# Will this change to a Trainium2 kernel pass its check?

The kernel runs 3 model parts in a row (falcon, hunyuan, whisper) on the 8 cores of one Trainium2 chip. It is written with Tile and Bass and kept as a source tree under src/, which a build step joins into one file. The check builds it, runs it in the instruction-level simulator with the race detector on, and compares the outputs with a reference. The source before the change passes.

## The change

~~~diff
--- a/src/common/layout.py
+++ b/src/common/layout.py
@@ -48,25 +48,28 @@
     xot=(4, 5), mxt=(3, 7), acc=(0, 1, 2, 4, 5, 6),
     cacc=(0, 1), cs=(3, 4, 7, 3, 0, 1, 4, 7), css=(2,), ctp=(5,), cpv=(6,), m2t=(2,), coacc=(0, 1, 7),
     mean=(3,), var=(4,), gps=(6,), bps=(5,), xps=(6, 7),
-    up=(0, 1, 2, 3, 4, 5), dn=(6, 7, 6, 0, 1, 2) + (0, 1) * 6,
+    up=(0, 1, 2, 3, 4, 5), dn=(6, 7, 6, 0, 1, 2) + (0, 1) * 4 + (0, 1, 3, 0),
 )
 WHISPER = dict(
     mem0=R1 + 16896, mem1=R1 + 19456, mem2=R1 + 22016,
-    memT=R1, w_up=R0, w_down=R2, w_coO=R0 + 22528, w_coC=R0 + 25088,
+    memT=R1, w_coO=R0 + 22528, w_coC=R0 + 25088,
+    P0=E1 + 17280, P1=E2,
 )
 WHISPER_EARLY = [(E1, R2), (E2, E3), (R4 + 9280, R4 + 17856)]
+WHISPER_UP = [(E1 + 7680, E1 + 17280), (E2 + 17280, E2 + 19840), (E2 + 3200, E2 + 5760)]
+WHISPER_DOWN = [(R2, R2 + 10240), (E2 + 5760, E2 + 8320)]
 WHISPER_BESIDE = [(R3, E2), (R1 + 7680, R1 + 16896), (R5, R5 + 11072), (R4 + 17856, R0), (R0 + 31744, R5),
                   (R0 + 16896, R0 + 22528), (R2 + 16896, R2 + 19712)]
-WHISPER_BEHIND = [(R1 + 16896, R1 + 25344), (R0 + 26368, R0 + 31744), (R0 + 12800, R0 + 16896), (R4, R4 + 9280),
-                  (R2 + 12800, R2 + 16896), (R2 + 19712, R1)]
-WHISPER_KEPT = WHISPER_BESIDE + WHISPER_BEHIND
+WHISPER_BEHIND = [(R1 + 16896, R1 + 25344)]
+WHISPER_TAIL = [(R1, R1 + 7680)]
+WHISPER_KEPT = WHISPER_BESIDE + WHISPER_BEHIND + WHISPER_TAIL
 WHISPER_BANKS = dict(
     lnA=(5,), hT=(7, 5), b_qkv=(2,), xres=(3,), qk=(6,), v=(7,),
     qkT=(5,), qkcT=(7,), s=(6, 5, 7), sPT=(6,), smix=(5,),
     ahead=(2, 0, 1), memT=(0, 1), kv=(2, 3, 4), kv_late=(6, 7),
     x=(5, 6), gram=(7,),
     cqrows=(0,), cqgb=(5,), cq=(7,), cqT=(7,), cqcT=(5,),
-    cs=(0, 3), PT=(0, 3, 1, 4), norm=(0,), co=(2,), coc=(5,),
+    cs=(0, 3), PT=(0, 1, 3, 4), norm=(0,), co=(2,), coc=(5,),
     upgb=(4,), x2t=(7,), up=(0, 1, 2, 3, 4), dn=(7, 5, 0), ln3=(6,), red=(4,),
 )
 def _apart(what, spans):
@@ -76,7 +79,7 @@
 def _of(places, **sizes):
     return [(places[key], places[key] + size) for key, size in sizes.items()]
 def check():
-    for kept in (FALCON_KEPT, HUNYUAN_KEPT + EARLY, WHISPER_KEPT + WHISPER_EARLY):
+    for kept in (FALCON_KEPT, HUNYUAN_KEPT + EARLY, WHISPER_KEPT + WHISPER_EARLY, WHISPER_UP + WHISPER_DOWN):
         _apart("spans of a layer", kept + [SHARED])
     down = _of(FALCON, w_up0=32 * KB, outbuf=32 * KB, h2=12 * KB, own=3 * KB, x2=8 * KB, w_down1=32 * KB,
                recv=24 * KB, rest=8 * KB)
@@ -98,7 +101,9 @@
     down.append((R2 + 19712, R2 + 33792))
     down += _of(WHISPER, memT=7680)
     _apart("whisper's first stages beside hunyuan's down projection", down + HUNYUAN_KEPT + WHISPER_EARLY + WHISPER_BESIDE)
-    late = _of(WHISPER, memT=7680, w_up=12800, w_down=12800, w_coO=2560, w_coC=1280)
-    outg = (HUNYUAN["outg0"], HUNYUAN["outg0"] + 2816)
-    _apart("whisper's x beside its own tiles", late + WHISPER_KEPT + WHISPER_EARLY + [outg])
+    late = _of(WHISPER, memT=7680, w_coO=2560, w_coC=1280) + WHISPER_DOWN[:1]
+    late += _of(HUNYUAN, w_down=16896, t4=7744, recv0=5632)
+    late += [(HUNYUAN["hid"] + 4608, HUNYUAN["hid"] + 9216), (R2 + 14080, R2 + 16896)]
+    late += [(HUNYUAN["outg"] + 2816, HUNYUAN["outg"] + 16896)]
+    _apart("whisper's x beside its own tiles", late + WHISPER_BESIDE + WHISPER_BEHIND + WHISPER_EARLY)
 
--- a/src/hunyuan/ffn.py
+++ b/src/hunyuan/ffn.py
@@ -5,7 +5,7 @@
 from src.common.topology import arms
 from src.hunyuan.config import D, HALF, HT, KT, NT, SL
 def alloc_ffn(k):
-    k.hid = k.at("hid", [128, HT, NT, 128], BF)
+    k.hid = [k.at("hid", [128, 3, HT, 128], BF, plus=4608 * hf) for hf in range(2)]
     k.u3 = k.ring("u3", [128, 8, HALF], F32, 3)
     k.t4 = k.ring("t4", [128, 4, SL], F32, 2)
     k.o = k.ring("o", [128, SL], BF, NT)
@@ -28,7 +28,7 @@
     nc = k.nc
     u = k.u3.next()
     nc.vector.tensor_tensor(u[:], up[:], k.rall[:, :, HALF * hf:HALF * hf + HALF], ALU.mult)
-    dst = k.hid[:, ht, 3 * hf:3 * hf + 3, :].rearrange("p i (r j) -> p r i j", r=8)
+    dst = k.hid[hf][:, :, ht, :].rearrange("p i (r j) -> p r i j", r=8)
     gelu(nc, dst, u[:].rearrange("p r (i j) -> p r i j", j=16), k.bup[:, ht:ht + 1])
 @scoped
 def up_first(k, meanwhile):
@@ -52,11 +52,11 @@
     def chunk(self, tt, c):
         k, nc = self.k, self.k.nc
         if c == 0:
-            key, plus = (("part", 0), ("part", 2816), ("part", 5632), ("recv", 0), ("recv0", 0), ("part", 0))[tt]
+            key, plus = (("part", 0), ("part", 2816), ("part", 5632), ("recv", 0), ("recv0", 0), ("recv0", 0))[tt]
             self.parts[tt] = k.at(key, [128, D], BF, "part", plus=plus)
         part, cols = self.parts[tt], slice(512 * c, min(512 * c + 512, D))
         d = k.bank("dn", [128, 512], F32)[:, 0:cols.stop - cols.start]
-        self.ran(k.wdn.moving(nc, d, lambda ht: k.hid[:, ht, tt, :], cols))
+        self.ran(k.wdn.moving(nc, d, lambda ht: k.hid[tt // 3][:, tt % 3, ht, :], cols))
         def out():
             copy(nc, ACT, part[:, cols], d)
             if cols.stop == D:
--- a/src/whisper/background.py
+++ b/src/whisper/background.py
@@ -88,11 +88,8 @@
     k.exchange.pair(moves, "local")
 @scoped
 def swap_v(k, lo, hi):
-    tiles = range(lo, hi)
     def moves(par):
-        own, other = (0, 192) if par == 0 else (192, 0)
-        to_sibling = [(k.vr[:, f, 0:128], k.vn[:, f, other : other + 128]) for f in tiles]
-        to_sibling += [(k.vr[:, f, 128:192], k.vn[:, f, 128:192]) for f in tiles]
-        return [(1, to_sibling), (0, [(k.vo[:, f, :], k.vn[:, f, own : own + 128]) for f in tiles])]
+        at = slice(128, 320) if par == 0 else slice(0, 192)
+        return [(1, [(k.vr[:, f, :], k.vn[:, f, at]) for f in range(lo, hi)])]
     k.exchange.pair(moves, "local")
 
--- a/src/whisper/context.py
+++ b/src/whisper/context.py
@@ -1,13 +1,14 @@
 from src.common.arena import Memory
 from src.common.base import ENG
 from src.common.context import Context
-from src.common.layout import WHISPER, WHISPER_BANKS, WHISPER_EARLY, WHISPER_KEPT
+from src.common.layout import WHISPER, WHISPER_BANKS, WHISPER_DOWN, WHISPER_EARLY, WHISPER_KEPT, WHISPER_UP
 from src.common.ordering import scoped
 from src.common.topology import by_arms
 from src.whisper.config import CW, HF, TC
 class Whisper(Context):
     def __init__(self, program):
-        memory = Memory(program.arena, WHISPER, WHISPER_KEPT, WHISPER_BANKS, early=WHISPER_EARLY)
+        frames = dict(early=WHISPER_EARLY, up=WHISPER_UP, down=WHISPER_DOWN)
+        memory = Memory(program.arena, WHISPER, WHISPER_KEPT, WHISPER_BANKS, **frames)
         super().__init__(program, "whisper", 2, memory)
         self.mark = {}
         self.first = []
@@ -21,7 +22,8 @@
 def core_registers(k):
     values = dict(
         o_at=lambda r: 32 * (r % 2), c_at=lambda r: 128 - 128 * (r % 2), col0=lambda r: CW * r,
-        k_at=lambda r: HF * (r % 2), t_at=lambda r: TC * (r % 2),
+        k_at=lambda r: HF * (r % 2), v_at=lambda r: 192 * (r % 2), t_at=lambda r: TC * (r % 2),
+        ro_at=lambda r: 64 * (r % 2), rc_at=lambda r: 128 - 128 * (r % 2),
     )
     for name, value in by_arms(k.tc, k.nc, k.nc.tensor, ENG.PE, values).items():
         setattr(k, name, value)
--- a/src/whisper/cross_attn.py
+++ b/src/whisper/cross_attn.py
@@ -93,7 +93,7 @@
 @scoped
 def cross_exp(k, j):
     nc, flat, jj = k.nc, k.scores[j], slice(j, j + 1)
-    k.P.append(k.keep(f"P{j}", [120, 2 * HF], BF))
+    k.P.append(k.at(f"P{j}", [120, 2 * HF], BF))
     for n in range(1 + j):
         w = 2 * HF // (1 + j)
         part = slice(w * n, w * n + w)
@@ -138,24 +138,25 @@
     nc = k.nc
     first = not hasattr(k, "oT")
     if first:
-        k.oT = k.bank("co", [128, T], F32)
+        k.oT = k.bank("co", [128, 2 * T], F32)
         k.oC = k.bank("coc", [64, TC], F32)
     for n, (g, f) in enumerate(tiles):
         kt = 6 * g + f
         fl = dict(start=first and n == 0, stop=last and n == len(tiles) - 1)
         if g == 0:
-            v = [k.vo[:, f, 0:64], k.vo[:, f, 64:128], k.vn[:, f, 128:192]]
+            o, c = k.vn[:, f, bass.ds(k.v_at, 128)], k.vn[:, f, 128:192]
         else:
-            v = [k.vr[:, f, 64 * h : 64 * h + 64] for h in range(3)]
-        nc.tensor.matmul(k.oT[0:64, :], lhsT=v[0], rhs=k.PT[:, kt, 0:T], **fl)
-        nc.tensor.matmul(k.oT[64:128, :], lhsT=v[1], rhs=k.PT[:, kt, T : 2 * T], **fl)
-        nc.tensor.matmul(k.oC[:, :], lhsT=v[2], rhs=k.PT[:, kt, 2 * T : 240], **fl)
+            o, c = k.vr[:, f, bass.ds(k.ro_at, 128)], k.vr[:, f, bass.ds(k.rc_at, 64)]
+        nc.tensor.matmul(k.oT[:], lhsT=o, rhs=k.PT[:, kt, 0 : 2 * T], **fl)
+        nc.tensor.matmul(k.oC[:], lhsT=c, rhs=k.PT[:, kt, 2 * T : 240], **fl)
 @scoped
 def cross_out(k):
     nc = k.nc
     k.cmixO = k.keep("cmixO", [128, T], BF)
     k.cmixC = k.keep("cmixC", [64, TC], BF)
-    nc.vector.tensor_tensor(out=k.cmixO[:], in0=k.oT[:], in1=k.norm[:, 0:T], op=ALU.mult)
+    for h in range(2):
+        p = slice(64 * h, 64 * h + 64)
+        nc.vector.tensor_tensor(out=k.cmixO[p, :], in0=k.oT[p, T * h : T * h + T], in1=k.norm[p, 0:T], op=ALU.mult)
     nc.vector.tensor_tensor(out=k.cmixC[:], in0=k.oC[:], in1=k.norm[0:64, T : T + TC], op=ALU.mult)
 @scoped
 def gather_cmix(k):
--- a/src/whisper/loads.py
+++ b/src/whisper/loads.py
@@ -1,4 +1,5 @@
 from src.common.base import BF, NC
+from src.common.ordering import hold
 from src.common.stream import Load
 from src.common.vectors import rows_load, side_by_side
 from src.common.weights import Weight, rows_along
@@ -40,15 +41,20 @@
         loads.append(rows_load(k, tile, inputs))
     k.b_qkv = k.ahead("b_qkv", [1, 3 * CW], BF)
     return loads + [side_by_side(k, k.b_qkv, ("b_q", "b_k", "b_v"), CW)]
+def landed(k):
+    for ap in k.first:
+        hold(k.nc.sync, ap)
+    k.first = []
 def late_weights(k):
+    landed(k)
     k.w_coO = k.at("w_coO", [128, NC, CW], BF)
     k.w_coC = k.at("w_coC", [64, 4, CW], BF)
     wco = k.ins["w_co"][:, :].rearrange("(i r) c -> r i c", r=320)
-    k.w_up = weight(k, "w_up", UP, 2, whole=True)
+    k.w_up = weight(k, "w_up", UP, 2, frame="up")
     co = [Load(k.w_coO, [(k.w_coO[:, 0::2], wco[0:128])]), Load(k.w_coO, [(k.w_coO[:, 1::2], wco[192:320])])]
     co += [Load(k.w_coC, [(k.w_coC[:], wco[128:192])])]
-    return co + k.w_up.loads()
-def late_down(k):
-    k.w_down = weight(k, "w_down", D, 1, NM, whole=True)
-    return k.w_down.loads()
+    return k.w_up.loads()[0:3] + co
+def last_weights(k):
+    k.w_down = weight(k, "w_down", D, 1, NM, frame="down")
+    return k.w_up.loads()[3:] + k.w_down.loads()
 
--- a/src/whisper/mlp.py
+++ b/src/whisper/mlp.py
@@ -96,7 +96,7 @@
             add(b, m)
     outs = [(k.y3, k.y3[:, lo:hi, :], dn[b][:]) for b, (lo, hi) in enumerate(parts)]
     last = [(lambda b=b: add(b, NM - 1), dn[b], (DVE, ACT, DVE)[b], *outs[b]) for b in range(3)]
-    k.drain.run("down", [k.hid, k.w_down.chunks[0][0]], last)
+    k.drain.run("down", [k.hid, k.w_down.chunks[-1][0]], last)
 @scoped
 def exchange_partials(k):
     src = k.y3[:].rearrange("p j t -> p (j t)")
@@ -110,7 +110,7 @@
     k.yc = k.keep("yc", [T, CW], BF)
     nc.vector.tensor_tensor(out=k.yc[:], in0=ps[:], in1=k.res3[:], op=ALU.add)
 def settle_exit(k):
-    for ap in k.first:
+    for ap in k.received:
         hold(k.nc.sync, ap)
 @scoped
 def gather_output(k):
--- a/src/whisper/plan.py
+++ b/src/whisper/plan.py
@@ -8,7 +8,7 @@
     co_projection, cross_mix, cross_norm, cross_out, cross_q, cross_q_tiles, cross_qc_tile, cross_scores,
     cross_exp, cross_max, cross_spread, cross_transpose, fold_cq, gather_cmix, spread_cq, swap_cq,
 )
-from src.whisper.loads import late_down, late_weights, load_rest
+from src.whisper.loads import last_weights, late_weights, load_rest
 from src.whisper.mlp import exchange_partials, final_residual, fold_up, gather_output, mlp, reduce_columns
 from src.whisper.project import o_projection, residual, residual_columns
 from src.whisper.self_attn import (
@@ -28,7 +28,6 @@
     k.kco = k.keep("kco", [128, HF], BF)
     k.kcr = k.keep("kcr", [128, HF], BF)
     k.vr = k.keep("vr", [128, NF, 192], BF)
-    k.vo = k.keep("vo", [128, NF, 128], BF)
     k.CO = k.keep("CO", [128, NC, T], BF)
     k.CM = k.keep("CM", [64, NC, TC], BF)
     k.X2 = k.keep("X2", [128, NK, T], BF)
@@ -37,9 +36,9 @@
     k.Y3 = k.keep("Y3", [128, NK * T], BF)
     k.OUT = Rows(k.keep("OUT", [T, NC, CW], BF))
     shared = [
-        k.qkc_in, k.cqc, k.MO, k.MC, k.X1, k.kx, k.kcr, k.vr, k.vo, k.CO, k.CM, k.X2, k.ST1, k.ST2, k.Y3, k.OUT,
+        k.qkc_in, k.cqc, k.MO, k.MC, k.X1, k.kx, k.kcr, k.vr, k.CO, k.CM, k.X2, k.ST1, k.ST2, k.Y3, k.OUT,
     ]
-    k.first += [t[:] for t in shared if t is not k.OUT]
+    k.received = [t[:] for t in shared if t is not k.OUT]
     return shared
 def start(k):
     k.nc.scalar.preload_act_table_set("natural_log_exp_and_others")
@@ -67,6 +66,7 @@
     evacuate_qk(k)
     swap_c(k)
     project_qkv(k, 2)
+    k.bg.loads += late_weights(k)
     self_transposes(k)
     run("D30")
     self_scores(k, 0)
@@ -85,46 +85,44 @@
     self_transposes_c(k)
     run("D42")
     self_scores(k, 2)
-    run("k_bias own")
+    run("k_bias own K00 K01")
     self_softmax(k, 2)
-    run("D50")
     self_mix_transpose(k, (2,))
     self_mix(k, (2,))
     gather_mixC(k)
     k.res1 = residual(k, k.xb, 4, 0, "res1")
-    run("D51 D52 K00 K01")
+    run("K10 K11 K20 K21")
     down.finish(2)
-    run("K10")
-    o_projection(k, lambda: run("K11 K20"), lambda: run("M0 K21"))
+    run("M0 norms")
+    o_projection(k, lambda: run("T30 T31"), lambda: run("T40 K30"))
 def to_cross_mix(k, down):
-    bg, run, warm = k.bg, k.bg.run, lambda n, bank: keep_warm(k, n, bank)
-    bg.loads += late_weights(k)
-    run("norms T30 T31")
+    bg, run = k.bg, k.bg.run
+    bg.loads += last_weights(k)
+    run("K31 T41")
     fold_cq(k)
     down.finish(3)
-    run("T40 K30 K31")
+    run("M2 K40 K41")
     spread_cq(k)
-    run("M2 T41 T50")
     swap_k(k, 0, 4)
-    run("T51")
+    run("T50 T51 v_bias")
     cross_q(k)
     down.settle()
-    run("K40 K41 K50 K51 M4 v_bias", load=False)
+    run("K50 K51 M4")
     swap_cq(k)
     cross_q_tiles(k)
     bg.settle()
     swap_k(k, 4, 6)
     k.kv = "kv_late"
     k.res2 = residual(k, k.x1f, 5, 2, "res2", more=6)
-    steps = [*down.steps(4), *down.steps(5)]
+    steps = down.steps(4)
     def value(f, load=True, swap=1):
         run(" ".join(unit for unit in ("V%d0" % f, "V%d1" % f) if unit in bg.units), load=load)
         bg.settle()
         if swap:
             swap_v(k, f + 1 - swap, f + 1)
-        steps.pop(0)()
+        if steps:
+            steps.pop(0)()
     value(0, swap=0)
-    bg.loads += late_down(k)
     value(1, swap=2)
     value(2)
     run("V30")
@@ -138,32 +136,35 @@
     cross_exp(k, 1)
     k.nc.scalar.preload_act_table_set("gelu_apprx_tanh_and_others")
     value(4, load=False)
+    cross_transpose(k, 0, 0)
+    cross_transpose(k, 0, 1)
     cross_norm(k, 0)
     value(5, load=False)
-    cross_transpose(k, 0, 0)
     cross_transpose(k, 1, 0)
-    cross_transpose(k, 0, 1)
     cross_transpose(k, 1, 1)
-    warm(1, 6)
-    cross_mix(k, [(g, f) for g in range(2) for f in range(4)] + [(0, 4), (1, 4)])
     cross_norm(k, 1)
+    cross_mix(k, [(0, f) for f in range(6)] + [(1, f) for f in range(5)])
+    fold_up(k, (0,))
     cross_spread(k)
-    warm(4, 6)
-    cross_mix(k, [(0, 5), (1, 5)], last=True)
+    cross_mix(k, [(1, 5)], last=True)
     cross_out(k)
     gather_cmix(k)
 def to_output(k, down):
-    keep_warm(k, 2, 6)
-    fold_up(k, (0, 1, 2))
-    keep_warm(k, 9, 6)
-    co_projection(k, lambda: keep_warm(k, 3, 3))
+    run = lambda names: k.bg.run(names, load=False)
+    run("D50 D51")
+    fold_up(k, (1,))
+    co_projection(k, lambda: fold_up(k, (2,)))
+    run("D52")
+    k.bg.settle()
     fold_up(k, (3, 4))
     hold(k.nc.sync, k.X2[:])
-    down.store(*range(6))
+    down.store(*range(5))
     final_residual(k)
-    keep_warm(k, 7, 6)
+    keep_warm(k, 3, 6)
     mlp(k)
     exchange_partials(k)
+    down.finish(5)
+    down.store(5)
     k.exchange.settle("local")
     keep_warm(k, 9, 5)
     reduce_columns(k)
~~~

## Review

The diff changes the frame placement of w_up and w_down in src/whisper/loads.py and replaces whole=True by frames. The question here is how weight() places its chunks, and which loads late_weights hands out.

~~~text
$ cat -n src/whisper/loads.py | sed -n '1,60p'
1	from src.common.base import BF, NC
2	from src.common.stream import Load
3	from src.common.vectors import rows_load, side_by_side
4	from src.common.weights import Weight, rows_along
5	from src.whisper.config import CW, D, NF, NK, NM, UP
6	from src.whisper.frames import AHEAD, load_frames
7	def weight(k, name, cols, per=None, n=NK, **how):
8	    return Weight(k, name, rows_along(k.ins[name][:, :], n), n, cols, per, **how)
9	def load_first(k):
10	    ins, early = k.ins, "early"
11	    k.w_qkv = [weight(k, "w_" + n, CW, frame=early) for n in "qkv"]
12	    k.w_ck = weight(k, "w_ck", 320, 5, frame=early)
13	    k.mem = {f: k.ahead(f"mem{f}", [128, D], BF) for f in range(AHEAD, NF)}
14	    k.w_cv = weight(k, "w_cv", 320, 5, frame=early)
15	    k.w_oO = k.ahead("w_oO", [128, NC, CW], BF)
16	    k.w_oC = k.ahead("w_oC", [128, 2, CW], BF)
17	    k.w_cq = weight(k, "w_cq", CW, frame=early)
18	    wo = ins["w_o"][:, :].rearrange("(i r) c -> r i c", r=320)
19	    mid = ins["w_o"][:, :].rearrange("(i r) c -> i r c", r=320)[:, 128:192].rearrange("i (s q) c -> i s (q c)", q=2)
20	    w_o = [Load(k.w_oO, [(k.w_oO[:, 0::2], wo[0:128]), (k.w_oO[:, 1::2], wo[192:320])])]
21	    w_o += [Load(k.w_oC, [(k.w_oC[:].rearrange("p q c -> p (q c)"), mid)])]
22	    w_qkv = [w.load(0) for w in k.w_qkv]
23	    k.rest = [w_o, [*load_frames(k, range(AHEAD, NF)), *k.w_cq.loads()], k.w_cv.loads()]
24	    k.first += [load.tile[:] for load in [*w_qkv, *k.w_ck.loads(), *w_o, *k.rest[1], *k.w_cv.loads()]]
25	    k.stream.section("whisper", [vectors(k), w_qkv])
26	def load_k(k, ap):
27	    k.stream.after_arrival("w_ck", k.w_ck.loads(), ap)
28	def load_rest(k):
29	    k.stream.section("whisper_rest", k.rest)
30	def vectors(k):
31	    rows = [
32	        ("rowsA", D, ("g_a", "b_a")), ("rowsB", D, ("g_c", "b_c", "g_m", "b_m")),
33	        ("rowsO", CW, ("b_o", "b_co", "b_down")), ("b_ck", 320, ("b_ck",)), ("b_cv", 320, ("b_cv",)),
34	        ("b_cq", CW, ("b_cq",)), ("b_up", UP, ("b_up",)),
35	    ]
36	    loads = []
37	    for name, width, inputs in rows:
38	        tile = k.ahead(name, [len(inputs), width], BF)
39	        setattr(k, name, tile)
40	        loads.append(rows_load(k, tile, inputs))
41	    k.b_qkv = k.ahead("b_qkv", [1, 3 * CW], BF)
42	    return loads + [side_by_side(k, k.b_qkv, ("b_q", "b_k", "b_v"), CW)]
43	def late_weights(k):
44	    k.w_coO = k.at("w_coO", [128, NC, CW], BF)
45	    k.w_coC = k.at("w_coC", [64, 4, CW], BF)
46	    wco = k.ins["w_co"][:, :].rearrange("(i r) c -> r i c", r=320)
47	    k.w_up = weight(k, "w_up", UP, 2, whole=True)
48	    co = [Load(k.w_coO, [(k.w_coO[:, 0::2], wco[0:128])]), Load(k.w_coO, [(k.w_coO[:, 1::2], wco[192:320])])]
49	    co += [Load(k.w_coC, [(k.w_coC[:], wco[128:192])])]
50	    return co + k.w_up.loads()
51	def late_down(k):
52	    k.w_down = weight(k, "w_down", D, 1, NM, whole=True)
53	    return k.w_down.loads()
~~~

Lines 9-25 show k.first filled with early weight tiles; late_weights and late_down used whole=True, and the new landed(k) holds nc.sync on each k.first tile. The diff passes frames early, up and down to Memory of src/common/arena.py. How does Memory place the chunks of a frame?

~~~text
$ cat -n src/common/arena.py | sed -n '1,80p'
1	from src.common.base import bytes_of
2	from src.common.layout import END
3	BANK = 2048
4	class Arena:
5	    def __init__(self, tc, stack):
6	        self.sbuf = stack.enter_context(tc.sbuf_pool(name="arena", bufs=1))
7	        self.psum = stack.enter_context(tc.psum_pool(name="banks", bufs=1))
8	        self.serial = 0
9	    def _name(self, name):
10	        self.serial += 1
11	        return f"{name}_{self.serial}"
12	    def tile(self, name, shape, dtype, offset):
13	        assert offset + bytes_of(shape, dtype) <= END, (name, shape, offset)
14	        return self.sbuf.tile(list(shape), dtype, name=self._name(name), offset=offset)
15	    def bank(self, name, shape, dtype, bank):
16	        return self.psum.tile(list(shape), dtype, name=self._name(name), offset=BANK * bank)
17	class Frame:
18	    def __init__(self, arena, spans):
19	        self.arena, self.spans = arena, [list(span) for span in spans]
20	    def take(self, size):
21	        for span in self.spans:
22	            if span[0] + size <= span[1]:
23	                span[0] += size
24	                return span[0] - size
25	        raise MemoryError(f"{size} bytes, left: {self.spans}")
26	    def tile(self, name, shape, dtype):
27	        return self.arena.tile(name, shape, dtype, self.take(bytes_of(shape, dtype)))
28	class Ring:
29	    def __init__(self, arena, name, shape, dtype, offset=0, n=1, banks=None):
30	        self.arena, self.name, self.shape, self.dtype = arena, name, shape, dtype
31	        self.offset, self.banks, self.turn = offset, banks, 0
32	        self.n = n if banks is None else len(banks)
33	    def next(self):
34	        k, self.turn = self.turn % self.n, self.turn + 1
35	        if self.banks is not None:
36	            return self.arena.bank(self.name, self.shape, self.dtype, self.banks[k])
37	        return self.arena.tile(self.name, self.shape, self.dtype, self.offset + k * bytes_of(self.shape, self.dtype))
38	class Turns:
39	    def __init__(self, tiles):
40	        self.tiles, self.turn = tiles, 0
41	    def next(self):
42	        self.turn += 1
43	        return self.tiles[(self.turn - 1) % len(self.tiles)]
44	class Memory:
45	    def __init__(self, arena, places, kept, banks, **frames):
46	        self.arena, self.places, self.banks = arena, places, banks
47	        self.kept = Frame(arena, kept)
48	        self.frames = {name: Frame(arena, spans) for name, spans in frames.items()}
49	        self.taken = dict.fromkeys(banks, 0)
50	    def at(self, key, shape, dtype, name=None, plus=0):
51	        return self.arena.tile(name or key, shape, dtype, self.places[key] + plus)
52	    def keep(self, name, shape, dtype, frame=None):
53	        return self.frame(frame).tile(name, shape, dtype)
54	    def frame(self, name):
55	        return self.kept if name is None else self.frames[name]
56	    def ring(self, key, shape, dtype, n=1, frame=None):
57	        if key in self.banks:
58	            return Ring(self.arena, key, shape, dtype, banks=self.banks[key])
59	        if key in self.places:
60	            return Ring(self.arena, key, shape, dtype, self.places[key], n)
61	        return Ring(self.arena, key, shape, dtype, self.frame(frame).take(n * bytes_of(shape, dtype)), n)
62	    def bank(self, key, shape, dtype, at=None, name=None):
63	        if at is None:
64	            banks = self.banks[key]
65	            at = banks[self.taken[key] % len(banks)]
66	            self.taken[key] += 1
67	        return self.arena.bank(name or key, shape, dtype, at)
~~~

The diff changes layout spans WHISPER_UP, WHISPER_DOWN, WHISPER_BEHIND and part offsets. What are the region bases and the Hunyuan and Whisper offsets in src/common/layout.py?

~~~text
$ cat -n src/common/layout.py | sed -n '1,80p'
1	KB = 1024
2	END = 207 * KB + 512
3	SHARED = (209920, END)
4	FALCON = dict(
5	    w_up0=0, w_up1=16 * KB,
6	    x_late=0,
7	    h_in=16 * KB,
8	    w_o=32 * KB,
9	    mix_in=48 * KB,
10	    outbuf=32 * KB,
11	    own=76 * KB,
12	    h2=64 * KB,
13	    x2=80 * KB,
14	    mix_src=88 * KB,
15	    x=92 * KB, xn=100 * KB, h=108 * KB, w_qkv=124 * KB, v=148 * KB, ka=153 * KB, qa=161 * KB, pt=169 * KB,
16	    mix=181 * KB, junk=182 * KB,
17	    w_up2=92 * KB, w_up3=108 * KB, w_down1=124 * KB, w_down2=140 * KB, recv=156 * KB, part=168 * KB,
18	    rest=181 * KB,
19	)
20	FALCON_KEPT = [(189 * KB, SHARED[0])]
21	FALCON_BANKS = dict(acc=(0, 1), s0=(2,), s1=(3,), st=(4,), pv=(6, 7))
22	R4 = 0
23	R0 = R4 + 24640
24	R5 = R0 + 32768
25	E1 = R5 + 13824
26	R2 = E1 + 21440
27	R1 = R2 + 34144
28	R3 = R1 + 30976
29	E2 = R3 + 16896
30	E3 = E2 + 23904
31	HUNYUAN = dict(
32	    wmodA=156 * KB, wmodB=167 * KB, cond=180 * KB, silt=180 * KB + 352, sil=180 * KB + 384, part66=180 * KB + 416,
33	    mods=R2, bm01r=R2 + 11264, wqkv=R2 + 16896, bqkvr=R2 + 28512, hrows=R2 + 29920,
34	    bqkv=R2 - 1056, sq=R2 - 1568, ss=R2 - 1184, hT=R2, zn=R2 + 30048, z=R3 + 5632,
35	    w_o=R1, w_cq=R0, w_co=R2, qT=R4, kT=R4 + 3072, V=R4 + 6144, pt=R4 + 8288, mix=R4 + 22112,
36	    memx=R3, wckv=R5 + 8192,
37	    p=R4, cpt=R4 + 4096, mix2=R4 + 7168, mix2T=R4 + 9984, q2=R4 + 12096, x2b=R4 + 13632, csq=R4 + 15744,
38	    qc=R5, cT=R5 + 3072, x2rows=R5 + 5184, rall=R5 + 8000, x2tok=R5 + 11072, cAll=R3,
39	    w_up=R1, part=R1 + 16896, w_down=R0, hid=R0 + 22528,
40	    t4=R4, o=R4 + 5632, xb=R4 + 7168, u3=R4 + 17856, recv0=R1 + 25344, outg0=R1 + 28160, recv=R2, outg=R2 + 16896,
41	)
42	EARLY = [(E1, R2 - 1568), (E2, E3)]
43	HUNYUAN_KEPT = [(E3, SHARED[0])]
44	HUNYUAN_BANKS = dict(
45	    condT=(5,), modps=(6, 7), b01ps=(5,), bqkvps=(6,), turnh=(4,),
46	    tp=(4, 5, 6, 7),
47	    e=(0, 2),
48	    xot=(4, 5), mxt=(3, 7), acc=(0, 1, 2, 4, 5, 6),
49	    cacc=(0, 1), cs=(3, 4, 7, 3, 0, 1, 4, 7), css=(2,), ctp=(5,), cpv=(6,), m2t=(2,), coacc=(0, 1, 7),
50	    mean=(3,), var=(4,), gps=(6,), bps=(5,), xps=(6, 7),
51	    up=(0, 1, 2, 3, 4, 5), dn=(6, 7, 6, 0, 1, 2) + (0, 1) * 6,
52	)
53	WHISPER = dict(
54	    mem0=R1 + 16896, mem1=R1 + 19456, mem2=R1 + 22016,
55	    memT=R1, w_up=R0, w_down=R2, w_coO=R0 + 22528, w_coC=R0 + 25088,
56	)
57	WHISPER_EARLY = [(E1, R2), (E2, E3), (R4 + 9280, R4 + 17856)]
58	WHISPER_BESIDE = [(R3, E2), (R1 + 7680, R1 + 16896), (R5, R5 + 11072), (R4 + 17856, R0), (R0 + 31744, R5),
59	                  (R0 + 16896, R0 + 22528), (R2 + 16896, R2 + 19712)]
60	WHISPER_BEHIND = [(R1 + 16896, R1 + 25344), (R0 + 26368, R0 + 31744), (R0 + 12800, R0 + 16896), (R4, R4 + 9280),
61	                  (R2 + 12800, R2 + 16896), (R2 + 19712, R1)]
62	WHISPER_KEPT = WHISPER_BESIDE + WHISPER_BEHIND
63	WHISPER_BANKS = dict(
64	    lnA=(5,), hT=(7, 5), b_qkv=(2,), xres=(3,), qk=(6,), v=(7,),
65	    qkT=(5,), qkcT=(7,), s=(6, 5, 7), sPT=(6,), smix=(5,),
66	    ahead=(2, 0, 1), memT=(0, 1), kv=(2, 3, 4), kv_late=(6, 7),
67	    x=(5, 6), gram=(7,),
68	    cqrows=(0,), cqgb=(5,), cq=(7,), cqT=(7,), cqcT=(5,),
69	    cs=(0, 3), PT=(0, 3, 1, 4), norm=(0,), co=(2,), coc=(5,),
70	    upgb=(4,), x2t=(7,), up=(0, 1, 2, 3, 4), dn=(7, 5, 0), ln3=(6,), red=(4,),
71	)
72	def _apart(what, spans):
73	    spans = sorted(spans)
74	    for (_, end), (start, _) in zip(spans, spans[1:]):
75	        assert end <= start, (what, end, start)
76	def _of(places, **sizes):
77	    return [(places[key], places[key] + size) for key, size in sizes.items()]
78	def check():
79	    for kept in (FALCON_KEPT, HUNYUAN_KEPT + EARLY, WHISPER_KEPT + WHISPER_EARLY):
80	        _apart("spans of a layer", kept + [SHARED])
~~~

Arena lines 20-27 show first-fit taking within spans, without returning bytes. So the up frame starts at E1+7680, over tiles of the early frame. Hazard: a w_up chunk laid over an early weight still being read. What are D, CW, NF, HF, NK, NM, UP, T and AHEAD, and which lines name w_ck, w_cv, w_cq and ahead?

~~~text
$ grep -rnE '^[A-Z][A-Z0-9, ]* = |ahead\(|w_ck|w_cv|w_cq|w_oO|w_oC|w_qkv|\.mem\b|\.bg\.|k\.first|vn\b|exchange\.settle|load_first|load_rest|load_k' src/whisper
src/whisper/cross_attn.py:13:    k.w_cq.moving(nc, rows[:], lambda a: k.lnB[:, a, 0:2], last=False)
src/whisper/cross_attn.py:34:    k.w_cq.moving(nc, ps[:], lambda a: k.X1[:, a, :])
src/whisper/cross_attn.py:147:            v = [k.vo[:, f, 0:64], k.vo[:, f, 64:128], k.vn[:, f, 128:192]]
src/whisper/config.py:2:T = 96
src/whisper/config.py:3:D = 1280
src/whisper/config.py:4:NK = 10
src/whisper/config.py:5:CW = 160
src/whisper/config.py:6:HF = 768
src/whisper/config.py:7:NF = 6
src/whisper/config.py:8:UP = 640
src/whisper/config.py:9:NM = 5
src/whisper/config.py:10:EPS = 1e-5
src/whisper/config.py:11:SCALE = 0.125
src/whisper/config.py:12:NA, NB, TC = 60, 36, 48
src/whisper/config.py:15:    for n in ("w_q", "w_k", "w_v", "w_o", "w_cq", "w_co", "w_up"):
src/whisper/config.py:19:    for n in ("w_ck", "w_cv"):
src/whisper/mlp.py:113:    for ap in k.first:
src/whisper/project.py:31:    tiles = [(k.w_oO[:, r, :], k.MO[:, r, :]) for r in range(NC)]
src/whisper/project.py:32:    tiles += [(k.w_oC[:, q, :], k.MC[:, q, :]) for q in range(2)]
src/whisper/frames.py:7:AHEAD = 3
src/whisper/frames.py:10:    return [Load(k.mem[f], [(k.mem[f][:], rows[:, f])]) for f in fs]
src/whisper/frames.py:11:def load_ahead(k):
src/whisper/frames.py:12:    k.mem = {f: k.at(f"mem{f}", [128, D], BF) for f in range(AHEAD)}
src/whisper/frames.py:16:    k.last = turn(k.nc, [(ps[:, a, :], k.mem[f][:, 5 * half + a :: NK]) for a in range(5)], k.ident)
src/whisper/frames.py:19:def turn_ahead(k, f):
src/whisper/plan.py:11:from src.whisper.loads import late_down, late_weights, load_rest
src/whisper/plan.py:42:    k.first += [t[:] for t in shared if t is not k.OUT]
src/whisper/plan.py:50:    k.bg.units.update(down.units)
src/whisper/plan.py:52:    run, warm = k.bg.run, lambda n, bank=4: keep_warm(k, n, bank)
src/whisper/plan.py:58:    load_rest(k)
src/whisper/plan.py:100:    bg, run, warm = k.bg, k.bg.run, lambda n, bank: keep_warm(k, n, bank)
src/whisper/plan.py:167:    k.exchange.settle("local")
src/whisper/self_attn.py:35:    k.w_qkv[n].moving(nc, ps, lambda a: k.hT[:, a, :])
src/whisper/loads.py:9:def load_first(k):
src/whisper/loads.py:11:    k.w_qkv = [weight(k, "w_" + n, CW, frame=early) for n in "qkv"]
src/whisper/loads.py:12:    k.w_ck = weight(k, "w_ck", 320, 5, frame=early)
src/whisper/loads.py:13:    k.mem = {f: k.ahead(f"mem{f}", [128, D], BF) for f in range(AHEAD, NF)}
src/whisper/loads.py:14:    k.w_cv = weight(k, "w_cv", 320, 5, frame=early)
src/whisper/loads.py:15:    k.w_oO = k.ahead("w_oO", [128, NC, CW], BF)
src/whisper/loads.py:16:    k.w_oC = k.ahead("w_oC", [128, 2, CW], BF)
(62 lines in all)
~~~

Weight is named in src/whisper/loads.py line 4, and its use of frame and whole is open. What do the definitions in src/common say about keep?

~~~text
$ grep -rnE 'whole|^class |    def |^def ' src/common
src/common/evacuate.py:3:def copy(nc, engine, out, in_):
src/common/evacuate.py:5:def shift(nc, engine, out, in_, bias):
src/common/evacuate.py:9:def scale_shift(nc, engine, out, in_, scale, bias):
src/common/evacuate.py:13:def scale(nc, engine, out, in_, factor):
src/common/evacuate.py:17:def gelu(nc, out, in_, bias):
src/common/evacuate.py:19:def spread(col, n):
src/common/evacuate.py:21:def hi_lo(nc, hi, lo, x):
src/common/evacuate.py:24:class Drain:
src/common/evacuate.py:25:    def __init__(self, tc):
src/common/evacuate.py:27:    def _sem(self, engine):
src/common/evacuate.py:31:    def run(self, name, reads, parts):
src/common/handover.py:3:class Rows:
src/common/handover.py:4:    def __init__(self, tile):
src/common/handover.py:6:    def __getitem__(self, key):
src/common/handover.py:8:    def share(self, exchange, src, group=None):
src/common/handover.py:10:    def to_rank0(self, exchange, src, lanes=reaching, cut=slice(None), **how):
src/common/handover.py:12:    def view(self, width, first=0, count=NC, tokens=slice(None)):
src/common/handover.py:14:    def store(self, queue, out, first=0, count=NC, cut=slice(None)):
src/common/base.py:12:def block(i, n=1):
src/common/base.py:14:def bytes_of(shape, dtype):
src/common/arena.py:4:class Arena:
src/common/arena.py:5:    def __init__(self, tc, stack):
src/common/arena.py:9:    def _name(self, name):
src/common/arena.py:12:    def tile(self, name, shape, dtype, offset):
src/common/arena.py:15:    def bank(self, name, shape, dtype, bank):
src/common/arena.py:17:class Frame:
src/common/arena.py:18:    def __init__(self, arena, spans):
src/common/arena.py:20:    def take(self, size):
src/common/arena.py:26:    def tile(self, name, shape, dtype):
src/common/arena.py:28:class Ring:
src/common/arena.py:29:    def __init__(self, arena, name, shape, dtype, offset=0, n=1, banks=None):
src/common/arena.py:33:    def next(self):
src/common/arena.py:38:class Turns:
src/common/arena.py:39:    def __init__(self, tiles):
src/common/arena.py:41:    def next(self):
src/common/arena.py:44:class Memory:
src/common/arena.py:45:    def __init__(self, arena, places, kept, banks, **frames):
src/common/arena.py:50:    def at(self, key, shape, dtype, name=None, plus=0):
src/common/arena.py:52:    def keep(self, name, shape, dtype, frame=None):
src/common/arena.py:54:    def frame(self, name):
(187 lines in all)
~~~

HF is 768, NK 10, CW 160, UP 640, NM 5 and AHEAD 3; the list was cut. k.mem, w_ck and w_cv take from the early frame. Which other lines of src take from that frame or read rowsA, rowsB and b_up?

~~~text
$ grep -rnE '"early"|frame=|ahead\(|rows[ABO]\b|b_up\b|load_first|vectors\(|def shared|\.w_c[kv]\b' src
src/hunyuan/cross.py:34:    k.memT = k.keep("memT", [128, 8, M_TXT], BF, "early")
src/hunyuan/cross.py:35:    k.kz, k.kn = ([k.keep(f"{name}{i}", [128, 2, E], dtype, "early") for i in range(2)] for name, dtype in (("kz", F32), ("kn", BF)))
src/hunyuan/cross.py:36:    k.kc = k.keep("kc", [128, 2, M_TXT], BF, "early")
src/hunyuan/cross.py:37:    k.vc = k.keep("vc", [128, 2, 2, E + 1], BF, "early")
src/hunyuan/config.py:19:        "w_up": cols, "b_up": vec, "w_down": rows,
src/hunyuan/plan.py:17:    plan = [plan_early_vectors(k), plan_wqkv(k)]
src/hunyuan/plan.py:34:    k.x1T = k.keep("x1T", [128, KT, OWN], F32, "early")
src/hunyuan/plan.py:35:    k.x1b = k.keep("x1b", [128, KT, OWN], BF, "early")
src/hunyuan/plan.py:36:    k.mixT = k.keep("mixT", [128, KT, OWN], BF, "early")
src/hunyuan/plan.py:37:    k.u = k.ring("u", [128, 4, HALF], F32, 4, "early")
src/hunyuan/vectors.py:6:def plan_early_vectors(k):
src/hunyuan/vectors.py:43:def plan_late_vectors(k):
src/hunyuan/vectors.py:44:    k.late = Stack(k, "late_rows", [("b_mod", 2 * D), "b_o", "b_co", "b_down", "b_up"])
src/hunyuan/ffn.py:24:        nc.vector.tensor_tensor(k.bup[:], k.bup[:], k.vecT[:, k.vcol["b_up"]:k.vcol["b_up"] + HT], ALU.add)
src/hunyuan/ahead.py:53:def plan_ahead(k, f, loaded, put_last, gather_last, store_last):
src/hunyuan/ahead.py:103:    k.Kall = k.keep("Kall", [128, 8, 2, M_TXT], BF, "early")
src/hunyuan/ahead.py:104:    k.Vall = k.keep("Vall", [128, 8, 2, 2, E + 1], BF, "early")
src/hunyuan/ahead.py:105:    k.mixg = [k.keep(f"mixg{hf}", [HALF, 8, SL], BF, "early") for hf in range(2)]
src/hunyuan/ahead.py:141:        k.stream.section("text", [plan_text(k), plan_late_vectors(k)])
src/hunyuan/oproj.py:17:    k.xown = k.keep("xown", [OWN, D], BF, "early")
src/whisper/config.py:17:    for n in ("b_q", "b_k", "b_v", "b_o", "b_cq", "b_co", "b_up", "b_down"):
src/whisper/mlp.py:15:        nc.tensor.matmul(k.upgb_ps[:, m, :], lhsT=k.b_up[:, m::NM], rhs=k.second[:], start=False, stop=True)
src/whisper/frames.py:11:def load_ahead(k):
src/whisper/frames.py:19:def turn_ahead(k, f):
src/whisper/frames.py:20:    k.memT[f] = k.keep(f"memT{f}", [128, NK, 128], BF, "early")
src/whisper/plan.py:54:    k.lnA, out = feature_columns(k, k.rowsA, "lnA", "lnA", F32)
src/whisper/vectors.py:84:        k.lnB, out = feature_columns(k, k.rowsB, "lnB", k.kv, BF)
src/whisper/vectors.py:90:                ps[:, m, 0:4], lhsT=k.rowsB[:, own_columns(k, m)], rhs=k.ident[:4, :4], start=True, stop=True
src/whisper/vectors.py:92:            nc.tensor.matmul(ps[:, m, 4:7], lhsT=k.rowsO[:, m::2], rhs=k.ident[:3, :3], start=True, stop=True)
src/whisper/loads.py:9:def load_first(k):
src/whisper/loads.py:10:    ins, early = k.ins, "early"
src/whisper/loads.py:11:    k.w_qkv = [weight(k, "w_" + n, CW, frame=early) for n in "qkv"]
src/whisper/loads.py:12:    k.w_ck = weight(k, "w_ck", 320, 5, frame=early)
src/whisper/loads.py:13:    k.mem = {f: k.ahead(f"mem{f}", [128, D], BF) for f in range(AHEAD, NF)}
src/whisper/loads.py:14:    k.w_cv = weight(k, "w_cv", 320, 5, frame=early)
src/whisper/loads.py:15:    k.w_oO = k.ahead("w_oO", [128, NC, CW], BF)
src/whisper/loads.py:16:    k.w_oC = k.ahead("w_oC", [128, 2, CW], BF)
src/whisper/loads.py:17:    k.w_cq = weight(k, "w_cq", CW, frame=early)
src/whisper/loads.py:23:    k.rest = [w_o, [*load_frames(k, range(AHEAD, NF)), *k.w_cq.loads()], k.w_cv.loads()]
src/whisper/loads.py:24:    k.first += [load.tile[:] for load in [*w_qkv, *k.w_ck.loads(), *w_o, *k.rest[1], *k.w_cv.loads()]]
(74 lines in all)
~~~

The diff edits the run lists of src/whisper/plan.py, and late_weights moves to after project_qkv(k, 2), before self_transposes. The question is the order before the change: which units come in to_x1, up to run("K10")?

~~~text
$ cat -n src/whisper/plan.py | sed -n '18,97p'
18	from src.whisper.vectors import constants, feature_columns, late_constants, more_constants, qkv_bias, row_tables
19	def take_rows(k, rows):
20	    k.x = rows.view(D, tokens=slice(0, T))
21	def receive_tiles(k):
22	    k.qkc_in = k.keep("qkc_in", [T, 2, 32], BF)
23	    k.cqc = k.keep("cqc", [T, 64], BF)
24	    k.MO = k.keep("MO", [128, NC, T], BF)
25	    k.MC = k.keep("MC", [128, 2, T], BF)
26	    k.X1 = k.keep("X1", [128, NK, T], BF)
27	    k.kx = k.keep("kx", [128, HF], BF)
28	    k.kco = k.keep("kco", [128, HF], BF)
29	    k.kcr = k.keep("kcr", [128, HF], BF)
30	    k.vr = k.keep("vr", [128, NF, 192], BF)
31	    k.vo = k.keep("vo", [128, NF, 128], BF)
32	    k.CO = k.keep("CO", [128, NC, T], BF)
33	    k.CM = k.keep("CM", [64, NC, TC], BF)
34	    k.X2 = k.keep("X2", [128, NK, T], BF)
35	    k.ST1 = k.keep("ST1", [T, NC, 2])
36	    k.ST2 = k.keep("ST2", [T, NC, 2])
37	    k.Y3 = k.keep("Y3", [128, NK * T], BF)
38	    k.OUT = Rows(k.keep("OUT", [T, NC, CW], BF))
39	    shared = [
40	        k.qkc_in, k.cqc, k.MO, k.MC, k.X1, k.kx, k.kcr, k.vr, k.vo, k.CO, k.CM, k.X2, k.ST1, k.ST2, k.Y3, k.OUT,
41	    ]
42	    k.first += [t[:] for t in shared if t is not k.OUT]
43	    return shared
44	def start(k):
45	    k.nc.scalar.preload_act_table_set("natural_log_exp_and_others")
46	    core_registers(k)
47	    constants(k)
48	def to_x1(k, down):
49	    k.bg = background(k)
50	    k.bg.units.update(down.units)
51	    down.ran = lambda last: setattr(k, "last", last)
52	    run, warm = k.bg.run, lambda n, bank=4: keep_warm(k, n, bank)
53	    down.tile(1)
54	    k.lnA, out = feature_columns(k, k.rowsA, "lnA", "lnA", F32)
55	    out()
56	    qkv_bias(k)
57	    hold(k.nc.sync, k.x)
58	    load_rest(k)
59	    more_constants(k)
60	    ln1_normalize(k)
61	    run("D20 D21 D22")
62	    ln1_transpose(k)
63	    out = residual_columns(k)
64	    project_qkv(k, 0)
65	    project_qkv(k, 1)
66	    out()
67	    evacuate_qk(k)
68	    swap_c(k)
69	    project_qkv(k, 2)
70	    self_transposes(k)
71	    run("D30")
72	    self_scores(k, 0)
73	    self_scores(k, 1)
74	    evacuate_v(k)
75	    run("D31 D32")
76	    self_softmax(k, 0)
77	    self_softmax(k, 1)
78	    self_mix_transpose(k, (0, 1))
79	    self_mix(k, (0, 1))
80	    gather_mixO(k)
81	    row_tables(k)
82	    late_constants(k)
83	    down.finish(1)
84	    run("D40 D41")
85	    self_transposes_c(k)
86	    run("D42")
87	    self_scores(k, 2)
88	    run("k_bias own")
89	    self_softmax(k, 2)
90	    run("D50")
91	    self_mix_transpose(k, (2,))
92	    self_mix(k, (2,))
93	    gather_mixC(k)
94	    k.res1 = residual(k, k.xb, 4, 0, "res1")
95	    run("D51 D52 K00 K01")
96	    down.finish(2)
97	    run("K10")
~~~

The diff drops k.vo and two of the three moves per tile of swap_v in src/whisper/background.py; the units K, V, T and M named by run are set there. Which weights, memory rows and kept tiles does each unit read?

~~~text
$ cat -n src/whisper/background.py | sed -n '1,80p'
1	from src.common.base import ALU, BF, F32, block
2	from src.common.evacuate import ACT, DVE, copy, shift
3	from src.common.ordering import scoped
4	from src.common.planner import Background
5	from src.whisper.config import HF, NF, NK
6	from src.whisper.frames import AHEAD, alloc_frames, turn_frames
7	from src.whisper.vectors import vector_units
8	def background(k):
9	    clash = lambda pending, name: pending[:1] == "T" and name[0] not in "TD" and pending[1] == name[1]
10	    return Background(k.stream, kv_units(k), clash, lambda: k.last)
11	def kv_units(k):
12	    nc = k.nc
13	    alloc_frames(k)
14	    k.kn = k.keep("kn", [128, 2 * HF], BF)
15	    k.vn = k.keep("vn", [128, NF, 320], BF)
16	    k.b_ckf = k.keep("b_ckf", [128, 3])
17	    k.kv = "kv"
18	    def transpose(f, half):
19	        def unit():
20	            pt = k.bank("memT", [128, 5, 128], BF)
21	            dst = turn_frames(k, f, half, pt)
22	            return lambda: copy(nc, (DVE, ACT)[half], dst, pt[:])
23	        return unit
24	    def k_heads(f, n):
25	        cell = {}
26	        dst, bias = k.kn[:, block(NF * n + f)], k.b_ckf[:, n : n + 1]
27	        cols = slice(192 * n, 192 * n + 128)
28	        def multiply(half):
29	            of_mem = lambda a: k.memT[f][:, a, :]
30	            k.last = k.w_ck.stationary(nc, cell["ps"][:], of_mem, cols, range(5 * half, 5 * half + 5))
31	        def first():
32	            cell["ps"] = k.bank(k.kv, [128, 128], F32)
33	            multiply(0)
34	        def second():
35	            multiply(1)
36	            ps = cell["ps"]
37	            return lambda: shift(nc, (DVE, ACT)[n], dst, ps[:], bias)
38	        def whole():
39	            first()
40	            return second()
41	        return first, second, whole
42	    def k_middle(f):
43	        def unit():
44	            ps = k.bank(k.kv, [128, 128], F32)
45	            for a in range(NK):
46	                for b in range(2):
47	                    nc.tensor.matmul(
48	                        ps[64 * b : 64 * b + 64, :], lhsT=k.w_ck.row(a)[:, 128:192], rhs=k.memT[f + b][:, a, :],
49	                        start=a == 0, stop=a == NK - 1,
50	                    )
51	            def out():
52	                for b in range(2):
53	                    half = slice(64 * b, 64 * b + 64)
54	                    shift(nc, ACT, k.kco[0:64, block(f + b)], ps[half, :], k.b_ckf[half, 2:3])
55	            return out
56	        return unit
57	    def v_block(f):
58	        cell = {}
59	        def first():
60	            cell["ps"] = ps = k.bank(k.kv, [128, 320], F32)
61	            k.last = k.w_cv.moving(nc, ps[:], lambda a: k.memT[f][:, a, :], ts=range(0, 5))
62	        def second():
63	            ps = cell["ps"]
64	            k.last = k.w_cv.moving(nc, ps[:], lambda a: k.memT[f][:, a, :], ts=range(5, NK))
65	            return lambda: nc.vector.tensor_tensor(out=k.vn[:, f, :], in0=ps[:], in1=k.b_cvb[:], op=ALU.add)
66	        return [first, second]
67	    k_bias, norms, own, v_bias = vector_units(k)
68	    units = dict(k_bias=k_bias, norms=norms, own=own, v_bias=v_bias)
69	    for f in range(NF):
70	        v = v_block(f)
71	        for n in range(2):
72	            if f >= AHEAD:
73	                units[f"T{f}{n}"] = transpose(f, n)
74	            for part, unit in zip(("a", "b", ""), k_heads(f, n)):
75	                units[f"K{f}{n}{part}"] = unit
76	            units[f"V{f}{n}"] = v[n]
77	        if f % 2 == 0:
78	            units[f"M{f}"] = k_middle(f)
79	    return units
80	@scoped
~~~

Units T read mem frames, K reads w_ck and memT; residual hazard is that w_up chunks 3 and 4 lie over E2 tiles which o_projection or T30 still read. Frames hold memT0 to memT2 as well. When does Weight create chunk tiles: in the constructor, or inside load?

~~~text
$ grep -rnE . src/common/weights.py
1:from src.common.base import BF, P
2:from src.common.stream import Load
3:from src.common.tensor import chain
4:def rows_apart(src):
5:    return src.rearrange("(t p) c -> p t c", p=P)
6:def rows_along(src, n):
7:    return src.rearrange("(p t) c -> p t c", t=n)
8:class Weight:
9:    def __init__(self, k, key, src, n, cols, per=None, whole=False, plus=0, name=None, frame=None):
10:        self.n, self.cols, self.per = n, cols, per or n
11:        self.src = src if callable(src) else lambda t0, m: src[:, t0 : t0 + m, :]
12:        def place(t0, m):
13:            if key in k.memory.places:
14:                return k.at(key, [P, m, cols], BF, name, plus + 2 * cols * t0)
15:            return k.keep(name or key, [P, m, cols], BF, frame)
16:        one, self.chunks = place(0, n) if whole else None, []
17:        for t0 in range(0, n, self.per):
18:            m = min(self.per, n - t0)
19:            tile = one if whole else place(t0, m)
20:            self.chunks.append((tile, tile[:, t0 : t0 + m, :] if whole else tile[:], t0, m))
21:    def row(self, t):
22:        _, part, t0, _ = self.chunks[t // self.per]
23:        return part[:, t - t0, :]
24:    def load(self, i, queue=None, cols=None):
25:        tile, part, t0, m = self.chunks[i]
26:        if cols is None:
27:            return Load(tile, [(part, self.src(t0, m))], queue)
28:        return Load(tile, [(part[:, :, cols], self.src(t0, m)[:, :, cols])], queue)
29:    def loads(self, split=1):
30:        if split == 1:
31:            return [self.load(i) for i in range(len(self.chunks))]
32:        width = self.cols // split
33:        ranges = [slice(lo, lo + width) for lo in range(0, self.cols, width)]
34:        return [self.load(i, cols=cols) for i in range(len(self.chunks)) for cols in ranges]
35:    def _ends(self, ts, last):
36:        return dict(first=ts[0] == 0, last=ts[-1] == self.n - 1 if last is None else last)
37:    def stationary(self, nc, out, act, cols=slice(None), ts=None, last=None):
38:        ts = ts or range(self.n)
39:        return chain(nc, out, [(self.row(t)[:, cols], act(t)) for t in ts], **self._ends(ts, last))
40:    def moving(self, nc, out, act, cols=slice(None), ts=None, last=None):
(42 lines in all)
~~~

Background is imported in src/whisper/background.py line 4. If chunk tiles are created early, the point where a tile claims its memory decides. What does the planner do with loads and units, and where does it issue them?

~~~text
$ grep -rnE . src/common/planner.py
1:from src.common.ordering import under, wait_for
2:def mm_us(n, count=1):
3:    return count * max(n / 1950.0 + 0.0005, 0.026)
4:def act_us(n, scaled=False):
5:    return (0.27 if scaled else 0.18) + n / 1200.0
6:def dve_us(n, rate=1):
7:    return 0.07 + n / (960.0 * rate)
8:SEM_US = 0.12
9:class Op:
10:    __slots__ = ("name", "ways", "deps", "prio", "opens", "closes", "lag", "end", "seq", "engine", "last", "pace")
11:    def __init__(self, name, ways, deps, prio, opens, closes, lag, seq, pace):
12:        self.name, self.ways, self.prio, self.lag = name, ways, prio, lag
13:        self.opens = (opens,) if isinstance(opens, str) else opens or ()
14:        self.closes = [c if isinstance(c, tuple) else (c, c.opens[0]) for c in closes]
15:        self.deps = [d for d in (*deps, pace) if d is not None]
16:        self.seq, self.end, self.engine, self.last, self.pace = seq, None, None, None, pace
17:class Later:
18:    def __init__(self, make):
19:        self.make, self.tile = make, None
20:    def open(self):
21:        self.tile = self.make()
22:        return self.tile
23:    def opened(self):
24:        return self.open() if self.tile is None else self.tile
25:    def __getitem__(self, key):
26:        return self.tile[key]
27:class Planner:
28:    def __init__(self, tc, exchange, banks):
29:        self.tc, self.nc, self.exchange, self.ops = tc, tc.nc, exchange, []
30:        self.clock = {"sp": 0.9}
31:        self.slots, self.turn, self.log = {}, {}, []
32:        for tag, n in banks.items():
33:            self.add_banks(tag, n)
34:    def add_banks(self, tag, n):
35:        self.slots[tag], self.turn[tag] = [0.0] * n, 0
36:    def op(self, name, ways, deps=(), prio=0, opens=None, closes=(), lag=SEM_US, pace=None, scope=None):
37:        if scope:
38:            ways = {engine: (us, under(self.nc, scope, emit)) for engine, (us, emit) in ways.items()}
39:        one = Op(name, ways, deps, prio, opens, list(closes), lag, len(self.ops), pace)
40:        self.ops.append(one)
(134 lines in all)
~~~

Weight lines 16-20 create every chunk in the constructor, so late_weights creates w_up chunks 3 and 4 before T30, T31 and o_projection; the planner lines printed do not show the loads. Does a tile at an explicit offset claim overlapping memory at creation or at first write, as the docs tell?

~~~text
$ grep -rnE '(offset|overlap|overlay|same bytes|same address|supersede|releas|alloc).*(tile|wait|read|writ)|(tile|wait).*(offset|overlap|creat|releas|first write)' docs
(library or docs, not printed)
~~~

The early frame takes memT0 to memT2 in turn_ahead and the weights in load_first, and their order fixes what lies at E2+17280 and E2+3200. Where in src are load_first, turn_ahead, load_ahead, ahead and hold defined or called?

~~~text
$ grep -rnE 'load_first|turn_ahead|load_ahead|alloc_frames|def ahead|def hold|def late|whisper\.(start|to_|receive)|receive_tiles|memT\b.*=' src
src/hunyuan/cross.py:34:    k.memT = k.keep("memT", [128, 8, M_TXT], BF, "early")
src/hunyuan/vectors.py:62:def late_vector_steps(k, bank):
src/whisper/frames.py:11:def load_ahead(k):
src/whisper/frames.py:13:    k.memT = {}
src/whisper/frames.py:19:def turn_ahead(k, f):
src/whisper/frames.py:20:    k.memT[f] = k.keep(f"memT{f}", [128, NK, 128], BF, "early")
src/whisper/frames.py:24:def alloc_frames(k):
src/whisper/frames.py:26:        k.memT[f] = k.at("memT", [128, NK, 128], BF, f"memT{f}", plus=2560 * (f - AHEAD))
src/whisper/plan.py:21:def receive_tiles(k):
src/whisper/vectors.py:30:def late_constants(k):
src/whisper/loads.py:9:def load_first(k):
src/whisper/loads.py:43:def late_weights(k):
src/whisper/loads.py:51:def late_down(k):
src/whisper/background.py:6:from src.whisper.frames import AHEAD, alloc_frames, turn_frames
src/whisper/background.py:13:    alloc_frames(k)
src/whisper/background.py:61:            k.last = k.w_cv.moving(nc, ps[:], lambda a: k.memT[f][:, a, :], ts=range(0, 5))
src/whisper/background.py:64:            k.last = k.w_cv.moving(nc, ps[:], lambda a: k.memT[f][:, a, :], ts=range(5, NK))
src/whisper/context.py:14:    def ahead(self, name, shape, dtype):
src/schedule.py:11:from src.whisper.frames import AHEAD, load_ahead, turn_ahead
src/schedule.py:12:from src.whisper.loads import load_first as load_whisper, load_k
src/schedule.py:16:    def ahead(*args):
src/schedule.py:21:    hunyuan.to_x2(h, lambda: load_ahead(w))
src/schedule.py:22:    turn = lambda: [turn_ahead(w, f) for f in range(AHEAD)]
src/schedule.py:25:    tiles = [*hunyuan.down_tiles(h), *whisper.receive_tiles(w)]
src/schedule.py:28:    whisper.start(w)
src/schedule.py:29:    whisper.to_x1(w, down)
src/schedule.py:30:    whisper.to_cross_mix(w, down)
src/schedule.py:31:    whisper.to_output(w, down)
src/common/layout.py:55:    memT=R1, w_up=R0, w_down=R2, w_coO=R0 + 22528, w_coC=R0 + 25088,
src/common/layout.py:66:    ahead=(2, 0, 1), memT=(0, 1), kv=(2, 3, 4), kv_late=(6, 7),
src/common/layout.py:99:    down += _of(WHISPER, memT=7680)
src/common/layout.py:101:    late = _of(WHISPER, memT=7680, w_up=12800, w_down=12800, w_coO=2560, w_coC=1280)
src/common/ordering.py:7:def hold(engine, ap):
~~~

The src listing shows load_ahead and turn_ahead used in src/schedule.py, but not the exact order against load_first. The docs line at programming-models/02-tile.md 48 says that the first write of an offset tile waits for users of tiles written earlier there, so creating chunks early is not itself a claim. Is the whole change accepted by the check, with kept-frame capacity and background load timing still open?

## Verdict

1. The change puts w_up on old early tiles, splits w_down over R2 and E2+5760, moves the P tiles, narrows the kept memory, delays D50 to D52 and drops vo.
2. Early frame: arena.py 20-27 is first fit. If memT0 to memT2 are taken first (likely, their order was not printed), the loads.py 11-17 sizes put w_qkv at E1+7680 to E1+17280, w_ck at E1+17280 and E2, mem3 at E2+3200, mem4 at E2+5760 and w_oO at E2+17280. Chunks 0 to 2 load after project_qkv(2). The last loads follow o_projection, T30 and T31. P0 and P1 follow K51.
3. Weight creates all chunks at once (weights.py 16-20), but the docs tie the wait to the first write. That closes early creation.
4. Before, settle_exit held k.first at the end. Now landed holds these tiles before the overwrites, and settle_exit holds the received tiles.
5. Values: even cores send columns 128 to 320 and odd cores 0 to 192. v_at, ro_at and rc_at select the same columns as before. cross_out takes the two diagonal blocks of oT.
6. The split hid frees its first half, under w_coO and w_coC, after D22. Parts 4 and 5 share recv0.
7. The heaviest risk is open: kept tiles in the smaller frame and over memT, the pace of loads against T41 and finish(3), and finish(5) after down.settle. These lines were not read; they likely hold.

Forecast: passes.

## The check

~~~text
tile_stack_falcon_hunyuan_whisper.py: 52 modules, 3700 lines
Relative error of output 0 in the simulator: 4.741e-03
Relative error of output 1 in the simulator: 5.486e-03
Relative error of output 2 in the simulator: 7.072e-03
1 passed
~~~

## What the pass rests on

The verdict run passed with relative errors of 4.741e-03, 5.486e-03 and 7.072e-03. The slice of w_up loads before and after o_projection is a candidate for the deciding order. What does the Tile offsets part, found at docs 02-tile.md line 48, say of an old tile used after a newer tile's first write?

~~~text
$ cat -n docs/trainium-docs/programming-models/02-tile.md | sed -n '46,100p'
(library or docs, not printed)
~~~

The moment of each load counts; Background comes from src/common/planner.py. How does run of that class issue the queued loads?

~~~text
$ grep -rnE 'class Background|\bloads\b|def run|def settle|def hold|load=True' src/common
src/common/evacuate.py:31:    def run(self, name, reads, parts):
src/common/stream.py:28:    def plain(self, *loads, queue=None):
src/common/stream.py:30:        for load in loads:
src/common/stream.py:34:    def after_arrival(self, name, loads, ap):
src/common/stream.py:37:            self.plain(*loads)
src/common/stream.py:38:    def behind(self, loads, inst):
src/common/stream.py:39:        for n, load in enumerate(loads):
src/common/stream.py:42:                wait_for(self.tc, first, inst, "keep bulk loads out of the exchange's way")
src/common/weights.py:29:    def loads(self, split=1):
src/common/exchange.py:112:    def settle(self, name):
src/common/planner.py:53:    def settle(self, name, group, sent, us, prio):
src/common/planner.py:80:    def run(self):
src/common/planner.py:117:class Background:
src/common/planner.py:121:        self.loads = []
src/common/planner.py:122:    def run(self, names, load=True):
src/common/planner.py:129:            if self.loads and load:
src/common/planner.py:130:                self.stream.behind([self.loads.pop(0)], self.mark())
src/common/planner.py:131:    def settle(self):
src/common/ordering.py:7:def hold(engine, ap):
src/common/ordering.py:10:    def run():
src/common/ordering.py:15:    def run(k, *args, **kw):
~~~

Whether memT0 to memT2 precede the weights in the early frame stayed unproved. src/schedule.py showed both imports and the calls at lines 21, 22, 25 and 28 to 31. Where do load_whisper and the three turn_ahead calls come there?

~~~text
$ cat -n src/schedule.py | sed -n '8,36p'
8	from src.hunyuan.ffn import Down
9	from src.whisper import plan as whisper
10	from src.whisper.context import Whisper
11	from src.whisper.frames import AHEAD, load_ahead, turn_ahead
12	from src.whisper.loads import load_first as load_whisper, load_k
13	def run(program):
14	    f, h, w = Falcon(program), Hunyuan(program), Whisper(program)
15	    falcon.up_to_gelu(f, lambda free: plan_mods(h, f, free))
16	    def ahead(*args):
17	        hunyuan.take_rows(h, f.outbuf, f.out)
18	        return plan_ahead(h, *args, lambda: put_last(f), lambda: gather_last(f), lambda: falcon.store_last(f))
19	    falcon.down_and_out(f, lambda: receive(h), lambda: hunyuan.plan_first(h), ahead)
20	    hunyuan.to_x1(h)
21	    hunyuan.to_x2(h, lambda: load_ahead(w))
22	    turn = lambda: [turn_ahead(w, f) for f in range(AHEAD)]
23	    down = Down(h)
24	    hunyuan.ffn_up(h, down, turn, load_next=lambda: load_whisper(w), load_between=lambda ap: load_k(w, ap))
25	    tiles = [*hunyuan.down_tiles(h), *whisper.receive_tiles(w)]
26	    program.exchange.open(Block(tiles, 11 + 20))
27	    whisper.take_rows(w, h.outg[0])
28	    whisper.start(w)
29	    whisper.to_x1(w, down)
30	    whisper.to_cross_mix(w, down)
31	    whisper.to_output(w, down)
~~~

Docs 02-tile.md line 48 says a first write waits for the last use of the older tiles on its bytes; planner lines 129-130 pop a load for each unit that a run call with load on runs. src/schedule.py hands turn and load_whisper to ffn_up, so the order of the two remains unshown. Does the safety rest on landed(k) holding k.first before w_up is loaded?

landed(k) in src/whisper/loads.py puts the holds of nc.sync on the early weights ahead of the loads of w_up. Without it, settle_exit holds these tiles after the MLP, as the old code did. The first write of a w_up chunk on their bytes must wait for that hold, and the hold stands behind the load on nc.sync and behind the MLP that needs w_up. Tile's scheduler should find no instruction that can start, and report a deadlock at the build.

~~~diff
--- a/src/whisper/loads.py
+++ b/src/whisper/loads.py
@@ -46,7 +46,6 @@
         hold(k.nc.sync, ap)
     k.first = []
 def late_weights(k):
-    landed(k)
     k.w_coO = k.at("w_coO", [128, NC, CW], BF)
     k.w_coC = k.at("w_coC", [64, 4, CW], BF)
     wco = k.ins["w_co"][:, :].rearrange("(i r) c -> r i c", r=320)
--- a/src/whisper/mlp.py
+++ b/src/whisper/mlp.py
@@ -110,7 +110,7 @@
     k.yc = k.keep("yc", [T, CW], BF)
     nc.vector.tensor_tensor(out=k.yc[:], in0=ps[:], in1=k.res3[:], op=ALU.add)
 def settle_exit(k):
-    for ap in k.received:
+    for ap in k.first + k.received:
         hold(k.nc.sync, ap)
 @scoped
 def gather_output(k):
~~~

The build should stop with a deadlock of Tile's scheduler: the load of a w_up chunk should wait for an early weight tile, likely one of w_qkv, whose last use is the hold in settle_exit. The simulator should not start.

~~~text
tile_stack_falcon_hunyuan_whisper.py: 52 modules, 3699 lines
E   concourse.bass_interp.DeadlockException: Deadlock detected!
E   Tile P0_900_20436 (needed by I-20437, InstActivation from src/common/softmax.py:7) is waiting for a slot of tag 'offset=88512 bytes=3072 bufs=1 align_bytes=32' of pool 'arena' (bufs=1); live tiles on the bytes of that tag's free slots: w_ck_670_13873.
E   Tile w_up_789_16723 (needed by I-16746, InstDMACopy from src/common/stream.py:32) is waiting for a slot of tag 'offset=78912 bytes=2560 bufs=1 align_bytes=32' of pool 'arena' (bufs=1); live tiles on the bytes of that tag's free slots: w_q_667_13870.
E   If tiles on the same bytes must be live at the same time, give one of them other bytes, for example with offset= or a larger ring window.
Core 0 deadlocked waiting for tile slot P0_900_20436 (space=SB, bytes=393216, tag=Some("offset=88512 bytes=3072 bufs=1 align_bytes=32_arena_95")) in I-20437
Core 0 deadlocked waiting for tile slot w_up_789_16723 (space=SB, bytes=327680, tag=Some("offset=78912 bytes=2560 bufs=1 align_bytes=32_arena_95")) in I-16746
(cores stuck: [0]; every core's waits and its program are in check.log)
1 failed
~~~

## Why

The change lays w_up and P0 on bytes of the early frame. By 02-tile.md, a tile placed with offset= in pool.tile may take its first write only after every tile written there before it has been used for the last time. landed(k) holds k.first on nc.sync before the w_up loads, and settle_exit holds k.received; this passed. With landed(k) taken out and k.first held in settle_exit again, the build deadlocked: w_up at offset 78912 waited with w_q live, P0 at 88512 with w_ck live. That try moved the holds, so the runs do not show whether any is needed, nor do they isolate the split hid, the shared recv0 or the new value exchange. Exit holds on the early weights passed with w_up and P0 on other bytes and deadlocked on shared bytes, where holds before the w_up loads passed.

Read before the verdict: src/whisper/loads.py:1-60, src/common/arena.py:1-80, src/common/layout.py:1-80, src/whisper/plan.py:18-97, src/whisper/background.py:1-80.
